# Will this change to a Trainium2 kernel pass its check?

The kernel runs 3 model parts in a row (ast, sdxl, stablelm) on the 8 cores of one Trainium2 chip. It is written with Tile and Bass and kept as a source tree under src/, which a build step joins into one file. The check builds it, runs it in the instruction-level simulator with the race detector on, and compares the outputs with a reference. The source before the change passes.

## The change

~~~diff
--- a/src/ast/layer.py
+++ b/src/ast/layer.py
@@ -26,6 +26,7 @@
     attention.first(env, cols)
 def publish(env):
     every = env.tile("y0.all")
-    env.exchange.gather([(every[:], env.tile("y0")[:])])
+    env.exchange.clear(every)
+    env.exchange.to_first([(every[:], env.tile("y0")[:])])
     env.nc.sync.dma_start(out=env.outs[0].rearrange("(r p) c -> p r c", r=CORES), in_=every[:])
 
--- a/src/common/exchange.py
+++ b/src/common/exchange.py
@@ -1,3 +1,5 @@
+from concourse import mybir
+from concourse.libnrt import CoreAddress, get_dma_mask_from_physical, logical_to_physical_core_id
 from src.common.shapes import CORES
 EVERYONE = [list(range(CORES))]
 class Exchange:
@@ -16,4 +18,24 @@
         self.send([[pair] for pair in pairs], "repeat", "R p f -> S p R f")
     def swap(self, waves):
         self.send(waves, "rearrange", "R p S f -> S p R f")
+    def clear(self, *targets):
+        for dst in targets:
+            self.env.nc.vector.memset(dst[:, 1:, :], 0.0)
+    def to_first(self, pairs):
+        tc, targets = self.env.tc, [dst for dst, _ in pairs]
+        for dst, src in pairs:
+            self.env.nc.vector.tensor_copy(dst[:, 0, :], src)
+        with tc.collective(replica_groups=EVERYONE, shared_outs=targets, sems=len(pairs)) as group:
+            for arm in tc.SwitchCoreId([mybir.EngineType.Pool]):
+                rank = arm.logical % CORES
+                chip = [logical_to_physical_core_id(arm.logical - rank + r, arm.node_id_4) for r in range(CORES)]
+                masks = [get_dma_mask_from_physical(core, chip[0]) for core in chip]
+                first = CoreAddress.from_physical(chip[0])
+                if not rank:
+                    group.wait_entry_barrier(synchronizes=[])
+                for arrived, (dst, src) in zip(group.sems, pairs):
+                    if rank:
+                        group.remote_dma(dst[:, rank, :], src, remote_sem=arrived, pid=first.pnc, routing_id=first.rid, dma_engine_mask=masks[rank])
+                    else:
+                        group.wait_inc(arrived, sum(mask.bit_count() for mask in masks[1:]), acquire=[dst])
 
--- a/src/sdxl/layer.py
+++ b/src/sdxl/layer.py
@@ -32,6 +32,7 @@
     env.nc.vector.tensor_copy(x[:, width:], before[:, : cfg.WIDTH - width])
 def publish(env):
     every = env.tile("y1.all")
-    env.exchange.gather([(every[:], env.tile("y1")[:, : cfg.WIDTH])])
+    env.exchange.clear(every)
+    env.exchange.to_first([(every[:], env.tile("y1")[:, : cfg.WIDTH])])
     env.nc.sync.dma_start(out=env.outs[1].rearrange("(r p) c -> p r c", r=CORES), in_=every[:])
 
--- a/src/stablelm/attention.py
+++ b/src/stablelm/attention.py
@@ -28,6 +28,7 @@
         work.run([lambda i=i: heads.scores(i) for i in range(cfg.HEADS)])
         heads.run()
 def send(env):
+    env.exchange.clear(*(env.tile(f"l.yall{b}") for b, _ in enumerate(ROWS)))
     env.exchange.gather([(env.tile(f"l.mall{j}")[:], env.tile(f"l.m{j}")[:]) for j in range(BLOCKS)])
 def out(env):
     weight, back, odd = env.tile("l.wo"), env.tile("l.back"), env.tile("l.odd")
@@ -46,7 +47,7 @@
                     y = env.tile(f"l.y{b}")
                     s.do("dve", env.nc.vector.tensor_copy, y[:size, :], out[b], needs=(made,))
 def end(env):
-    env.exchange.gather([(env.tile(f"l.yall{b}")[:size], env.tile(f"l.y{b}")[:size]) for b, (_, size) in enumerate(ROWS)])
+    env.exchange.to_first([(env.tile(f"l.yall{b}")[:size], env.tile(f"l.y{b}")[:size]) for b, (_, size) in enumerate(ROWS)])
     for b, (at, size) in enumerate(ROWS):
         every = env.tile(f"l.yall{b}")
         env.nc.sync.dma_start(out=env.outs[2][at : at + size, :].rearrange("p (r c) -> p r c", r=CORES), in_=every[:size])
--- a/src/stablelm/plan.py
+++ b/src/stablelm/plan.py
@@ -36,6 +36,6 @@
         *(Buffer(f"l.m{i}", [PART, cfg.TOKENS], BF16, "l.qkv", "l.out") for i in range(cfg.MINE // PART)),
         *(Buffer(f"l.mall{i}", [PART, CORES, cfg.TOKENS], BF16, "l.attn", "l.out") for i in range(cfg.MINE // PART)),
         *(Buffer(f"l.y{b}", [PART, cfg.MINE], BF16, "l.out", "l.end") for b, _ in enumerate(ROWS)),
-        *(Buffer(f"l.yall{b}", [PART, CORES, cfg.MINE], BF16, "l.out", "l.end") for b, _ in enumerate(ROWS)),
+        *(Buffer(f"l.yall{b}", [PART, CORES, cfg.MINE], BF16, "l.attn", "l.end") for b, _ in enumerate(ROWS)),
     ]
 
~~~

## Review

The diff replaces gather by to_first in three places and adds clear to Exchange in src/common/exchange.py. What do gather, send and the rest of the class do with barriers, semaphores and targets before the change?

~~~text
$ cat -n src/common/exchange.py | sed -n '1,30p'
1	from src.common.shapes import CORES
2	EVERYONE = [list(range(CORES))]
3	class Exchange:
4	    def __init__(self, env):
5	        self.env = env
6	    def send(self, waves, kind, pattern):
7	        tc = self.env.tc
8	        targets = [dst for wave in waves for dst, _ in wave]
9	        with tc.collective(replica_groups=EVERYONE, shared_outs=targets, sems=len(waves)) as group:
10	            for arrived, wave in zip(group.sems, waves):
11	                count = 0
12	                for dst, src in wave:
13	                    count += group.remote_dma_broadcast_einops(dst, src, remote_sem=arrived, **{kind: pattern})
14	                group.wait_inc(arrived, count, acquire=[dst for dst, _ in wave])
15	    def gather(self, pairs):
16	        self.send([[pair] for pair in pairs], "repeat", "R p f -> S p R f")
17	    def swap(self, waves):
18	        self.send(waves, "rearrange", "R p S f -> S p R f")
~~~

Lines 6-14 of src/common/exchange.py showed one collective per send, with one semaphore per wave and a wait_inc acquiring the targets, and no explicit entry barrier. The diff's to_first calls group.wait_entry_barrier with an empty synchronizes list on the first core alone. Where does the library define the collective, wait_entry_barrier, remote_dma and SwitchCoreId?

~~~text
$ grep -rnE 'def (collective|wait_entry_barrier|remote_dma|remote_dma_broadcast_einops|wait_inc|SwitchCoreId|get_dma_mask_from_physical|logical_to_physical_core_id|from_physical)\b|entry_barrier' lib/concourse
(library or docs, not printed)
~~~

Lines 6-14 of src/common/exchange.py gave the old exchange. The diff also moves the first stage of l.yall from l.out to l.attn in src/stablelm/plan.py. Which other buffers share these stages in that plan, and how are the stages named?

~~~text
$ cat -n src/stablelm/plan.py | sed -n '1,42p'
1	from src.common import columns, gathered
2	from src.common.arena import Buffer
3	from src.common.shapes import BF16, CORES, F32, PART, SHARD, blocks
4	from src.stablelm import config as cfg
5	COLUMNS = 2 * cfg.COLS + 6
6	ROWS = blocks(cfg.TOKENS, PART)
7	MEETINGS = [(b, r, at - cfg.SENT * r) for b, (at, size) in enumerate(ROWS) for r in range(CORES) if -size < at - cfg.SENT * r < cfg.SENT]
8	EARLIEST = -min(start for _, _, start in MEETINGS)
9	WINDOW = EARLIEST + max(start for _, _, start in MEETINGS)
10	def tables():
11	    return [
12	        Buffer("l.angles", [PART, 2, len(ROWS), cfg.TURNED // 2], BF16, "l.vectors", "l.tables"),
13	        Buffer("l.turned", [cfg.TURNED // 2, 2, cfg.TOKENS], BF16, "l.tables", "l.tables"),
14	        Buffer("l.raw", [PART, 2 * PART + 2], F32, "l.vectors", "l.tables"),
15	        Buffer("l.masks", [PART, 2, PART], F32, "l.vectors", "l.tables"),
16	        Buffer("l.pick", [cfg.TURNED // 2, PART], BF16, "l.tables", "l.tables"),
17	        Buffer("l.rotate", [PART, PART], BF16, "l.tables", "l.qkv"),
18	        Buffer("l.mask", [PART, 2, PART], BF16, "l.tables", "l.qkv"),
19	        Buffer("l.odd.raw", [SHARD, WINDOW + PART], F32, "l.vectors", "l.tables"),
20	        Buffer("l.odd", [SHARD, WINDOW + PART], BF16, "l.tables", "l.out"),
21	        Buffer("l.cos", [PART, cfg.TOKENS], F32, "l.tables", "l.qkv"),
22	        Buffer("l.sin", [PART, cfg.TOKENS], F32, "l.tables", "l.qkv"),
23	    ]
24	def buffers():
25	    return [
26	        *columns.buffers("l", COLUMNS, "l.vectors", "l.tables", "l.qkv"),
27	        *tables(),
28	        Buffer("l.n", [SHARD, cfg.WIDTH], BF16, "s.sum", "l.norm"),
29	        *gathered.buffers("l", cfg.COLS, cfg.GATHER_WAVES, cfg.SENT, "s.sum", "l.qkv", "s.down"),
30	        Buffer("l.back", [SHARD, CORES, cfg.MINE], BF16, "s.sum", "l.out"),
31	        Buffer("l.wqkv", [PART, cfg.COLS, 3 * cfg.MINE], BF16, "s.up", "l.qkv"),
32	        Buffer("l.wo", [PART, cfg.COLS, cfg.MINE], BF16, "s.up", "l.out"),
33	        *(Buffer(f"l.flat{i}", [PART, cfg.TOKENS], BF16, "l.qkv", "l.qkv") for i in range(4)),
34	        *(Buffer(f"l.{n}{i}", [PART, cfg.TOKENS], F32, "l.qkv", "l.qkv") for i in range(4) for n in ("straight", "crossed")),
35	        Buffer("l.qbias", [PART, 2], F32, "l.tables", "l.qkv"),
36	        *(Buffer(f"l.m{i}", [PART, cfg.TOKENS], BF16, "l.qkv", "l.out") for i in range(cfg.MINE // PART)),
37	        *(Buffer(f"l.mall{i}", [PART, CORES, cfg.TOKENS], BF16, "l.attn", "l.out") for i in range(cfg.MINE // PART)),
38	        *(Buffer(f"l.y{b}", [PART, cfg.MINE], BF16, "l.out", "l.end") for b, _ in enumerate(ROWS)),
39	        *(Buffer(f"l.yall{b}", [PART, CORES, cfg.MINE], BF16, "l.out", "l.end") for b, _ in enumerate(ROWS)),
40	    ]
~~~

The grep pointed to lib/concourse/tile.py lines 1108 to 1214 for remote_dma and wait_entry_barrier, and lines 38-39 of src/stablelm/plan.py gave l.y the span l.out to l.end; stage order stays unread. From the diff's use of these calls: what do remote_dma and wait_entry_barrier order, and with an empty list?

~~~text
$ cat -n lib/concourse/tile.py | sed -n '1138,1216p'
(library or docs, not printed)
~~~

Lines 1200-1209 of lib/concourse/tile.py showed that wait_entry_barrier puts the wait for the entry barrier on the Pool queue, unless the basic block already holds it, and then orders later use of the listed addresses after it. The collective definition was placed by the earlier grep at line 2266. From the diff's collective with shared_outs: does the entry signal wait for earlier accesses to the targets, so the memset precedes remote writes?

~~~text
$ cat -n lib/concourse/tile.py | sed -n '2266,2345p'
(library or docs, not printed)
~~~

Lines 2266-2345 of lib/concourse/tile.py showed that collective takes semaphores from a ring and starts an entry barrier, without yet showing what it orders. The docstring goes on from line 2345. Same question from the diff's shared_outs and src: does the barrier wait for this core's earlier use of the targets, and what happens when the collective closes?

~~~text
$ cat -n lib/concourse/tile.py | sed -n '2345,2424p'
(library or docs, not printed)
~~~

The lines read did not settle the question on the memset, but lines 2363-2367 of lib/concourse/tile.py ask for alternate_barrier_sems where a body's transfers leave some cores of a replica group untied to others, lest a signal count early; the diff's to_first omits it. This is the first hazard; others are the memset against remote writes, and the outputs of cores other than the first. From the diff's publish and end: what order have the three in the run?

~~~text
$ cat -n src | sed -n '1,1p'
cat: src: Is a directory
~~~

That read printed no source, so the order of the publishes is still unanswered. A search over src/ for the diff's names publish, end, gather, swap, collective and outs should list them. Which collectives follow each changed one, is alternate_barrier_sems used, and where are the outputs of each core returned?

~~~text
$ grep -rnE 'publish|\.end\b|\.(gather|swap|send)\(|def send|collective|outs\b|out_specs|alternate|"l\.(attn|out|end)", \[|^ *(Stage|Step)\(' src
src/main.py:35:def tile_stack_ast_sdxl_stablelm_kernel(tc, ins, outs):
src/main.py:37:        env = Env(tc, ins, outs)
src/sdxl/layer.py:17:        "s.norm": lambda: (attention.gather(env), enter(env, env.tile("y0"))),
src/sdxl/layer.py:19:        "s.attn": lambda: attention.send(env),
src/sdxl/layer.py:23:        "s.mnorm": lambda: mlp.gather(env),
src/sdxl/layer.py:25:        "s.down": lambda: mlp.send(env),
src/sdxl/layer.py:27:        "s.publish": lambda: publish(env),
src/sdxl/layer.py:33:def publish(env):
src/sdxl/layer.py:35:    env.exchange.gather([(every[:], env.tile("y1")[:, : cfg.WIDTH])])
src/sdxl/layer.py:36:    env.nc.sync.dma_start(out=env.outs[1].rearrange("(r p) c -> p r c", r=CORES), in_=every[:])
src/sdxl/mlp.py:15:    Gathered(env, "s.2", cfg.COLS, cfg.GATHER_WAVES).send()
src/sdxl/mlp.py:30:def send(env):
src/sdxl/mlp.py:31:    Shares(env, "s", WAVES).send()
src/sdxl/plan.py:55:        Buffer("y1", [SHARD, cfg.NEXT_WIDTH], BF16, "s.sum", "s.publish"),
src/sdxl/memory.py:26:    env.exchange.gather([(keys[:].rearrange(flat[1]), k[:].rearrange(flat[0])), (vals[:].rearrange(flat[1]), v[:].rearrange(flat[0]))])
src/sdxl/attention.py:16:    Gathered(env, "s.1", cfg.COLS, cfg.GATHER_WAVES).send()
src/sdxl/attention.py:19:    outs = [env.tile(f"s.mu{u}") for u in range(len(UNIT_SLOTS))]
src/sdxl/attention.py:33:        units = [Unit(u, slot, outs[u], (queries[u],), (keys[slot],), ()) for u, slot in enumerate(UNIT_SLOTS)]
src/sdxl/attention.py:42:def send(env):
src/sdxl/attention.py:43:    outs = [env.tile(f"s.mu{u}") for u in range(len(UNIT_SLOTS))]
src/sdxl/attention.py:45:    places = [(whole[part, :, half, :], outs[2 * i + half][:]) for i, part in enumerate((LOW, HIGH)) for half in (0, 1)]
src/sdxl/attention.py:46:    env.exchange.swap([places, [(middle[:], outs[4][:])]])
src/schedule.py:4:    + ["s.norm", "s.qkv", "s.attn", "s.out", "a.publish", "s.cross", "s.cout", "s.mnorm", "s.up", "s.down", "s.sum"]
src/schedule.py:5:    + ["l.norm", "s.publish", "l.qkv", "l.attn", "l.out", "l.end"]
src/common/shares.py:27:    def send(self):
src/common/shares.py:31:        self.env.exchange.swap(waves)
src/common/shares.py:54:            follow.end()
src/common/rows.py:9:        outs = [banks.flat(i)[:SHARD, :size] for i, (_, size) in enumerate(cuts)]
src/common/rows.py:11:        for out, (at, size) in zip(outs, cuts):
src/common/rows.py:13:        for out, (at, size) in zip(outs, cuts):
src/common/rows.py:15:        for out, (at, size) in zip(outs, cuts):
src/common/rows.py:22:        follow.end()
src/common/gathered.py:22:    def send(self):
src/common/gathered.py:24:        self.env.exchange.gather([(dst[:].rearrange(flat[0]), src[:].rearrange(flat[1])) for dst, src in zip(self.every, self.sent)])
src/common/env.py:4:    def __init__(self, tc, ins, outs):
src/common/env.py:5:        self.tc, self.nc, self.ins, self.outs = tc, tc.nc, ins, outs
src/common/exchange.py:6:    def send(self, waves, kind, pattern):
src/common/exchange.py:9:        with tc.collective(replica_groups=EVERYONE, shared_outs=targets, sems=len(waves)) as group:
src/common/exchange.py:16:        self.send([[pair] for pair in pairs], "repeat", "R p f -> S p R f")
src/common/exchange.py:18:        self.send(waves, "rearrange", "R p S f -> S p R f")
(78 lines in all)
~~~

Lines 4-5 of src/schedule.py put a.publish before s.cross and s.publish before l.qkv and l.attn; with 78 matches the listing was cut, so core outputs and uses of alternate_barrier_sems are not fully shown. From the docstring printed at lines 2363-2367: where does the library refuse or detect a second barrier signal of an untied body?

~~~text
$ grep -rnE 'alternate_barrier_sems|tie every|ties every|not tie|next ready signal|signals? again|diverges between cores|ahead of the switch' lib/concourse
(library or docs, not printed)
~~~

The grep listed no check that detects an untied body in the Python library, so that question stays open beyond line 2363; it pointed to lib/concourse/tile.py line 2572, a message about a wait ahead of the switch. Following the diff's tc.SwitchCoreId inside the collective: is a switch with its barrier wait inside the arms refused, and what does it demand of the arms?

~~~text
$ cat -n lib/concourse/tile.py | sed -n '2552,2631p'
(library or docs, not printed)
~~~

Lines 2559-2573 of lib/concourse/tile.py refuse a body that never waited for its entry barrier, and, unless its path waits otherwise, one in which only some arms of a switch on the partition id wait; each arm of the diff waits, the first by wait_entry_barrier, others by their send. A further hazard: remote_dma in the diff has no local_sem, so the source y0 may be reused early. From the class docstring found at line 619: what guards a source without local_sem, and what when collectives share a barrier?

~~~text
$ cat -n lib/concourse/tile.py | sed -n '610,689p'
(library or docs, not printed)
~~~

Lines 619-636 of lib/concourse/tile.py answered both: a send without local_sem gets a tracked completion semaphore, and a core cannot issue the ready signal of the next collective on the same groups, stream and alternate_barrier_sems before its own receives have landed. The first grep placed wait_inc at line 727. The diff calls it in the first core's arm alone: does its announced count bind the other cores, so that they hang, or leave their next signal free?

~~~text
$ cat -n lib/concourse/tile.py | sed -n '727,800p'
(library or docs, not printed)
~~~

Lines 756-760 of lib/concourse/tile.py answered that the arms of a tc.SwitchCoreId can each declare their own total for one slot, and that the join raises a smaller total to the largest, so the other cores likely do not hang and their next signal likely stays free. The hazard on the shared barrier semaphore weighs most; the placement of l.yall and the outputs of cores other than the first remain unread, and the order of the memset against remote writes remains unsettled. Does the check report an unordered increment on a semaphore?

## Verdict

1. The change replaces three gathers by to_first: seven cores send to the first, and only the first announces arrivals.
2. Before, exchange.py lines 9-14 made each core broadcast and announce arrivals. A core's next ready signal on the same groups, stream and alternate_barrier_sems waits for its own receives (tile.py 619-623), so it followed the peers' sends, which carried their barrier waits.
3. Now cores other than the first receive nothing. After its barrier such a core can signal the next collective while another still waits for a third core's signal, and the early increment makes up that count. Both signals use one set of barrier semaphores; lines 2363-2367 ask for alternate_barrier_sems here, and the diff does not pass it. schedule.py lines 4-5 put a.publish and s.publish before later stages that likely exchange again. This fires as a semaphore race.
4. Skipped barrier: lines 2567-2573 refuse only skipping arms; each arm waits. Closed.
5. Hang on unequal counts: the join pads the other arms (756-760). Closed.
6. Source reuse: without local_sem Tile tracks completion (632-636). Closed.
7. Memset against remote writes: lines 2366-2368 concern the turn of the semaphores, while lines 2353-2355 say the first step, outside HBM pairs, carries the shared addresses, so the signal likely follows the memset. Open, but light.
8. Earlier l.yall placement could exhaust memory, and outputs of the other cores could differ; both are open, and weigh less than step 3.

Forecast: semaphore race.

## The check

~~~text
tile_stack_ast_sdxl_stablelm.py: 46 modules, 1806 lines
E   concourse.bass_interp.WorkerRaceCondition: Worker process crashed during simulation: 1 (exit code 1), 3 (exit code 1), 5 (exit code 1), 7 (exit code 1), 8 (exit code 1)
E   Worker 1 raised bass_rust.SemaphoreRace: Pool (I-8344) waits for semaphore $255 monotonic_255 >= 192, which can be met by core 0 (I-2541) (incremented it to 178), core 5 (I-2541) (incremented it to 180), core 6 (I-2541) (incremented it to 182), core 2 (I-2541) (incremented it to 184), core 7 (I-2541) (incremented it to 186), core 1 (I-2541) (incremented it to 188), core 4 (I-2541) (incremented it to 190), core 3 (I-2541) (incremented it to 192) and also by core 5 (I-2541) (incremented it to 180), core 6 (I-2541) (incremented it to 182), core 2 (I-2541) (incremented it to 184), core 7 (I-2541) (incremented it to 186), core 1 (I-2541) (incremented it to 188), core 4 (I-2541) (incremented it to 190), core 3 (I-2541) (incremented it to 192), core 5 (I-3506) (incremented it to 194): on hardware the wait may pass after either.
E   (The other workers' errors are in this exception's `raised`, and on stderr.)
1 failed
~~~

## Finding the cause

The check answered yes: a SemaphoreRace on semaphore 255 at a wait for 192 that core 5's next signal I-3506 can also meet. What do the other lines of check.log say about which cores, waits and source lines raised, so that the collective behind I-2541 is named?

~~~text
$ grep -rnE 'I-2541|I-3506|I-8344|raised |Race|src/' check.log
35:bass_rust.SemaphoreRace: Pool (I-2544) waits for semaphore $255 monotonic_255 >= 192, which can be met by core 6 (I-2541) (incremented it to 178), core 5 (I-2541) (incremented it to 180), core 2 (I-2541) (incremented it to 182), core 7 (I-2541) (incremented it to 184), core 1 (I-2541) (incremented it to 186), core 0
49:bass_rust.SemaphoreRace: Pool (I-2545) waits for semaphore $255 monotonic_255 >= 192, which can be met by core 7 (I-2541) (incremented it to 178), core 5 (I-2541) (incremented it to 180), core 6 (I-2541) (incremented it to 182), core 2 (I-2541) (incremented it to 184), core 1 (I-2541) (incremented it to 186), core 0
63:bass_rust.SemaphoreRace: Pool (I-8344) waits for semaphore $255 monotonic_255 >= 192, which can be met by core 0 (I-2541) (incremented it to 178), core 5 (I-2541) (incremented it to 180), core 6 (I-2541) (incremented it to 182), core 2 (I-2541) (incremented it to 184), core 7 (I-2541) (incremented it to 186), core 1
77:bass_rust.SemaphoreRace: Pool (I-2551) waits for semaphore $255 monotonic_255 >= 192, which can be met by core 2 (I-2541) (incremented it to 178), core 5 (I-2541) (incremented it to 180), core 6 (I-2541) (incremented it to 182), core 7 (I-2541) (incremented it to 184), core 1 (I-2541) (incremented it to 186), core 0
91:bass_rust.SemaphoreRace: Pool (I-2546) waits for semaphore $255 monotonic_255 >= 192, which can be met by core 4 (I-2541) (incremented it to 178), core 5 (I-2541) (incremented it to 180), core 6 (I-2541) (incremented it to 182), core 2 (I-2541) (incremented it to 184), core 7 (I-2541) (incremented it to 186), core 1
105:E   concourse.bass_interp.WorkerRaceCondition: Worker process crashed during simulation: 1 (exit code 1), 3 (exit code 1), 5 (exit code 1), 7 (exit code 1), 8 (exit code 1)
106:E   Worker 1 raised bass_rust.SemaphoreRace: Pool (I-8344) waits for semaphore $255 monotonic_255 >= 192, which can be met by core 0 (I-2541) (incremented it to 178), core 5 (I-2541) (incremented it to 180), core 6 (I-2541) (incremented it to 182), core 2 (I-2541) (incremented it to 184), core 7 (I-2541) (increment
~~~

The printed SemaphoreRace names a monotonic semaphore, likely the barrier's, whose wait two sets of increments can meet. The docstring at lines 2363-2367 of lib/concourse/tile.py offers alternate_barrier_sems, and the grep showed a refusal text at line 1998 about mixing. When does that refusal apply, and which key and token does the flag give?

~~~text
$ cat -n lib/concourse/tile.py | sed -n '1906,1985p'
(library or docs, not printed)
~~~

Check.log showed five Pool waits, I-2544, I-2545, I-2546, I-2551 and I-8344, that the increments I-2541 can meet, and in the check's message core 5's I-3506 is the competing one; lines 1907-1918 of lib/concourse/tile.py gave the flag its own key for a collective without a stream. The ends of the long lines were cut. Which collective and which instructions do the full lines after line 35 name?

~~~text
$ cat -n check.log | sed -n '22,66p'
22	Worker 7 failed:
35	bass_rust.SemaphoreRace: Pool (I-2544) waits for semaphore $255 monotonic_255 >= 192, which can be met by core 6 (I-2541) (incremented it to 178), core 5 (I-2541) (incremented it to 180), core 2 (I-2541) (incremented it to 182), core 7 (I-2541) (incremented it to 184), core 1 (I-2541) (incremented it to 186), core 0 (I-2541) (incremented it to 188), core 4 (I-2541) (incremented it to 190), core 3 (I-2541) (incremented it to 192) and also by core 5 (I-2541) (incremented it to 180), core 2 (I-2541) (incremented it to 182), core 7 (I-2541) (incremented it to 184), core 1 (I-2541) (incremented it to 186), core 0 (I-2541) (incremented it to 188), core 4 (I-2541) (incremented it to 190), core 3 (I-2541) (incremented it to 192), core 5 (I-3506) (incremented it to 194): on hardware the wait may pass after either.
36	Worker 8 failed:
49	bass_rust.SemaphoreRace: Pool (I-2545) waits for semaphore $255 monotonic_255 >= 192, which can be met by core 7 (I-2541) (incremented it to 178), core 5 (I-2541) (incremented it to 180), core 6 (I-2541) (incremented it to 182), core 2 (I-2541) (incremented it to 184), core 1 (I-2541) (incremented it to 186), core 0 (I-2541) (incremented it to 188), core 4 (I-2541) (incremented it to 190), core 3 (I-2541) (incremented it to 192) and also by core 5 (I-2541) (incremented it to 180), core 6 (I-2541) (incremented it to 182), core 2 (I-2541) (incremented it to 184), core 1 (I-2541) (incremented it to 186), core 0 (I-2541) (incremented it to 188), core 4 (I-2541) (incremented it to 190), core 3 (I-2541) (incremented it to 192), core 5 (I-3506) (incremented it to 194): on hardware the wait may pass after either.
50	Worker 1 failed:
63	bass_rust.SemaphoreRace: Pool (I-8344) waits for semaphore $255 monotonic_255 >= 192, which can be met by core 0 (I-2541) (incremented it to 178), core 5 (I-2541) (incremented it to 180), core 6 (I-2541) (incremented it to 182), core 2 (I-2541) (incremented it to 184), core 7 (I-2541) (incremented it to 186), core 1 (I-2541) (incremented it to 188), core 4 (I-2541) (incremented it to 190), core 3 (I-2541) (incremented it to 192) and also by core 5 (I-2541) (incremented it to 180), core 6 (I-2541) (incremented it to 182), core 2 (I-2541) (incremented it to 184), core 7 (I-2541) (incremented it to 186), core 1 (I-2541) (incremented it to 188), core 4 (I-2541) (incremented it to 190), core 3 (I-2541) (incremented it to 192), core 5 (I-3506) (incremented it to 194): on hardware the wait may pass after either.
64	Worker 3 failed:
~~~

The full lines, printed for workers 7, 8 and 1, repeat that the Pool wait for 192 can also be met once core 5's I-3506 counts in place of one I-2541; they name no collective by source line, so the collective is likely an early publish. The refusal text at line 1998 of lib/concourse/tile.py was not read further. Does taking two barrier sets in turn for to_first cure the semaphore race?

The message names semaphore 255, likely the barrier's: Pool waits for 192, reached by the signals I-2541 of eight cores at 2 each, from 176 to 192, yet seven of them and core 5's next signal I-3506 also make 192. The collective of to_first in src/common/exchange.py brings this about. Cores other than the first only send, so after its own wait a core has no arrivals of this body to hold its next ready signal (lib/concourse/tile.py lines 619-623). Core 5's next signal can count while another core's wait still lacks one I-2541, in the printed full lines the waiting core's own. The changed line is the tc.collective call in to_first: it shares the barrier set of send, though its body does not tie each core to each other (lines 2363-2367).

~~~diff
--- a/src/common/exchange.py
+++ b/src/common/exchange.py
@@ -25,7 +25,7 @@
         tc, targets = self.env.tc, [dst for dst, _ in pairs]
         for dst, src in pairs:
             self.env.nc.vector.tensor_copy(dst[:, 0, :], src)
-        with tc.collective(replica_groups=EVERYONE, shared_outs=targets, sems=len(pairs)) as group:
+        with tc.collective(replica_groups=EVERYONE, shared_outs=targets, sems=len(pairs), alternate_barrier_sems=True) as group:
             for arm in tc.SwitchCoreId([mybir.EngineType.Pool]):
                 rank = arm.logical % CORES
                 chip = [logical_to_physical_core_id(arm.logical - rank + r, arm.node_id_4) for r in range(CORES)]
~~~

The build should accept the flag, and the barrier of to_first should count on two sets of its own in turn, apart from the set of send, so that no next signal meets its wait. The check likely passes; the outputs of cores other than the first remain the main unread risk.

~~~text
tile_stack_ast_sdxl_stablelm.py: 46 modules, 1806 lines
Relative error of output 0 in the simulator: 3.862e-03
Relative error of output 1 in the simulator: 4.693e-03
Relative error of output 2 in the simulator: 4.713e-03
1 passed
~~~

## Why

In src/common/exchange.py, to_first has seven cores send to the first, which alone announces arrivals, so no arrivals of that body hold back a sending core's next ready signal. Its collective named the same groups as send's, with neither a stream nor alternate_barrier_sems. The run raised SemaphoreRace on semaphore 255: a Pool wait for 192 could be met by eight I-2541 increments, or by seven of them and core 5's I-3506. The patch added only alternate_barrier_sems=True to to_first, and the check passed. The runs do not isolate whether both the separation from send's set and the alternation were needed.

Here gathers in the three places passed without alternate_barrier_sems, to_first without it failed, and to_first with it passed.

Read before the verdict: src/common/exchange.py:1-30, src/stablelm/plan.py:1-42, lib/concourse/tile.py:1138-1216, lib/concourse/tile.py:2266-2345, lib/concourse/tile.py:2345-2424, src:1-1, lib/concourse/tile.py:2552-2631, lib/concourse/tile.py:610-689, lib/concourse/tile.py:727-800.
